# Will this change to a Trainium2 kernel pass its check?

The kernel runs 3 model parts in a row (nemotron, olmoe, olmo) on the 8 cores of one Trainium2 chip. It is written with Tile and Bass and kept as a source tree under src/, which a build step joins into one file. The check builds it, runs it in the instruction-level simulator with the race detector on, and compares the outputs with a reference. The source before the change passes.

## The change

~~~diff
--- a/src/nemotron/down.py
+++ b/src/nemotron/down.py
@@ -18,44 +18,50 @@
     if k % 2:
         return L.nc.scalar.activation(out=out, in_=ps, func=ACT.Copy, scale=scale)
     return times(L.nc, out, ps, scale)
-def products(L, banks, columns):
+def products(L, banks, columns, i):
+    for ps, column in zip(banks, columns):
+        L.nc.tensor.matmul(
+            ps[:], lhsT=L.hid[i][:, 0:NEXT_T], rhs=tile_of(L, i, column), start=i == 0, stop=i == FF_T - 1
+        )
+def products_below(L, banks, qs, i):
+    for ps, q in zip(banks, qs):
+        for h in range(2):
+            L.nc.tensor.matmul(
+                ps[64 * h : 64 * (h + 1), :], lhsT=L.hid[i][:, NEXT_T:T], rhs=tile_of(L, i, below_columns(h, q)),
+                start=i == 0, stop=i == FF_T - 1,
+            )
+def send_next(L):
+    tile, columns = L.sb.part.tile, range(0, NEXT_D, 512)
+    part = tile([NEXT_T, NEXT_D], BF16, "part_next")
+    L.part_below = tile([NEXT_T, 3, 512], BF16, "part_below")
+    L.part_right = tile([NEXT_T, 1024], BF16, "part_right")
+    banks, below = [L.ps("down") for _ in columns], [L.ps("down") for _ in range(2)]
     for i in range(FF_T):
-        for ps, column in zip(banks, columns):
-            L.nc.tensor.matmul(
-                ps[:], lhsT=L.hid[i][:, 0:NEXT_T], rhs=tile_of(L, i, column), start=i == 0, stop=i == FF_T - 1
-            )
-def products_below(L, banks, qs):
-    for i in range(FF_T):
-        for ps, q in zip(banks, qs):
-            for h in range(2):
-                L.nc.tensor.matmul(
-                    ps[64 * h : 64 * (h + 1), :], lhsT=L.hid[i][:, NEXT_T:T], rhs=tile_of(L, i, below_columns(h, q)),
-                    start=i == 0, stop=i == FF_T - 1,
-                )
-def send_next(L):
-    part, columns = L.sb.part.tile([NEXT_T, NEXT_D], BF16, "part_next"), range(0, NEXT_D, 512)
-    banks = [L.ps("down") for _ in columns]
-    products(L, banks, columns)
+        products(L, banks, columns, i)
+        if i < FF_T - 1:
+            products_below(L, below, (0, 1), i)
     for k, ps in enumerate(banks):
         move_out(L, k, by_columns(part)[:, k], ps[:], L.rstd_rows[:, 0:1])
     scatter_rows(L, L.parts[:], part[:])
     load_fourth(L, L.xchg.sent(L.parts))
-    L.part_below = L.sb.part.tile([NEXT_T, 3, 512], BF16, "part_below")
-    L.part_right = L.sb.part.tile([NEXT_T, 1024], BF16, "part_right")
-def below(L, qs):
-    banks = [L.ps("down") for _ in qs]
-    products_below(L, banks, qs)
-    for q, ps in zip(qs, banks):
+    products_below(L, below, (0, 1), FF_T - 1)
+    for q, ps in enumerate(below):
         move_out(L, q, L.part_below[:, q], ps[:], L.rstd_rows[:, 1:2])
-def right(L):
-    columns = (NEXT_D, NEXT_D + 512)
-    banks = [L.ps("down") for _ in columns]
-    products(L, banks, columns)
-    for k, ps in enumerate(banks):
-        move_out(L, k, by_columns(L.part_right)[:, k], ps[:], L.rstd_rows[:, 0:1])
-    scatter_rows(L, L.parts_right[:], L.part_right[:])
-def send_below(L):
-    below(L, (2,))
-    flat = lambda tile: tile[:].rearrange("p q c -> p (q c)")
-    L.xchg.scatter(flat(L.parts_below), flat(L.part_below), "R (h S a) f -> S (R h a) f", sizes={"h": 2})
+class Rest:
+    def __init__(self, L):
+        self.L, self.right, self.below = L, [L.ps("down") for _ in range(2)], [L.ps("down")]
+    def add_right(self, tiles):
+        for i in tiles:
+            products(self.L, self.right, (NEXT_D, NEXT_D + 512), i)
+    def add_below(self, tiles):
+        for i in tiles:
+            products_below(self.L, self.below, (2,), i)
+    def send(self):
+        L = self.L
+        for k, ps in enumerate(self.right):
+            move_out(L, k, by_columns(L.part_right)[:, k], ps[:], L.rstd_rows[:, 0:1])
+        scatter_rows(L, L.parts_right[:], L.part_right[:])
+        move_out(L, 1, L.part_below[:, 2], self.below[0][:], L.rstd_rows[:, 1:2])
+        flat = lambda tile: tile[:].rearrange("p q c -> p (q c)")
+        L.xchg.scatter(flat(L.parts_below), flat(L.part_below), "R (h S a) f -> S (R h a) f", sizes={"h": 2})
 
--- a/src/olmoe/attend.py
+++ b/src/olmoe/attend.py
@@ -9,11 +9,11 @@
 def make_room(L):
     L.st_every = L.sb.make.tile([N_CORES, 2 * T], F32, "st_every")
     return (L.st_every,)
-def attend(L):
+def start(L):
     load_rest(L)
     transpose_x(L)
     input_rms(L)
-    keep_warm(L, 3)
+def attend(L):
     L.ps_qk, L.ps_v = L.ps("qk", [T, 2, DC]), L.ps("v", [T, DC])
     L.st = L.sb.work.tile([T, 2], F32, "st")
     project(L, L.ps_qk[:, 0], "w_q")
--- a/src/schedule.py
+++ b/src/schedule.py
@@ -30,7 +30,6 @@
 from src.olmoe.overflow import overflow
 from src.olmoe.plan import BANKS as E_BANKS
 from src.olmoe.rows import TRANSFERS, make_room, rows, share
-WARM_X = 8
 WARM_X2 = 10
 def run(p):
     n = Layer(p, "nemotron", p.outs[0], N_BANKS, warm_cols=128)
@@ -61,16 +60,20 @@
     with n.xchg.block("sum", room, n_down.TRANSFERS + 1, own_sends=True):
         n_down.send_next(n)
         n_finish.own_centers(n, e.ownsel)
+        n_finish.open_next(n)
+        rest = n_down.Rest(n)
+        rest.add_right(range(3))
         enter("n.finish")
-        n_down.below(n, (0, 1))
-        n_finish.open_next(n)
         n_finish.sum_next(n, e.x, e.rowsel)
         e_loads.load_ahead(e)
         e_prepare.spread_input_gain(e)
-        n_down.right(n)
-        n_down.send_below(n)
-        keep_warm(e, WARM_X)
+        rest.add_right(range(3, 6))
+        rest.add_below(range(6))
         enter("e.attend")
+        e_attend.start(e)
+        rest.add_right(range(6, 9))
+        rest.add_below(range(6, 9))
+        rest.send()
         e_attend.attend(e)
 def olmoe(enter, n, e, o):
     n_finish.store_next(n, e.x)
~~~

## Review

The diff rewrites src/nemotron/down.py around L.ps("down") banks and a class Rest. This look opens src/schedule.py, the file of the third hunk, to ask in what order the two layers are built, which bank plans they get and what stands around the block with n_down.TRANSFERS.

~~~text
$ cat -n src/schedule.py | sed -n '1,80p'
1	from src.common.base import BF16
2	from src.common.layer import Layer
3	from src.common.pe import keep_warm
4	from src.nemotron import down as n_down
5	from src.nemotron import finish as n_finish
6	from src.nemotron import loads as n_loads
7	from src.nemotron.attend import attend as n_attend
8	from src.nemotron.config import NEXT_D, NEXT_T
9	from src.nemotron.plan import BANKS as N_BANKS
10	from src.nemotron.project import project as n_project
11	from src.nemotron.start import start as n_start
12	from src.nemotron.up import expand as n_expand
13	from src.olmo import finish as o_finish
14	from src.olmo import loads as o_loads
15	from src.olmo import prepare as o_prepare
16	from src.olmo import qkv as o_qkv
17	from src.olmo.config import B, D
18	from src.olmo.mlp import mlp
19	from src.olmo.plan import BANKS as O_BANKS
20	from src.olmo.project import project as o_project
21	from src.olmo.scores import all_scores, early_keys
22	from src.olmo.values import mix
23	from src.olmoe import attend as e_attend
24	from src.olmoe import finish as e_finish
25	from src.olmoe import loads as e_loads
26	from src.olmoe import prepare as e_prepare
27	from src.olmoe.down import down as e_down
28	from src.olmoe.experts import expand as e_expand
29	from src.olmoe.experts import gather as e_gather
30	from src.olmoe.overflow import overflow
31	from src.olmoe.plan import BANKS as E_BANKS
32	from src.olmoe.rows import TRANSFERS, make_room, rows, share
33	WARM_X = 8
34	WARM_X2 = 10
35	def run(p):
36	    n = Layer(p, "nemotron", p.outs[0], N_BANKS, warm_cols=128)
37	    e = Layer(p, "olmoe", p.outs[1], E_BANKS)
38	    o = Layer(p, "olmo", p.outs[2], O_BANKS)
39	    nemotron(p.arena.enter, n, e)
40	    olmoe(p.arena.enter, n, e, o)
41	    olmo(p.arena.enter, n, e, o, p)
42	def nemotron(enter, n, e):
43	    enter("n.start")
44	    n_start(n)
45	    enter("n.attend")
46	    n_attend(n)
47	    enter("n.project")
48	    sent = n_project(n)
49	    enter("n.up")
50	    n_loads.load_third(n, [sent])
51	    n.c.fill_rest()
52	    e_prepare.load_small_inputs(e)
53	    e_prepare.make_constants(e)
54	    n_finish.make_selectors(n)
55	    n_expand(n)
56	    enter("n.down")
57	    e_prepare.finish_constants(e)
58	    n_finish.fill_selectors(n)
59	    e.x = e.sb.x.tile([NEXT_T, NEXT_D], BF16, "e_x")
60	    room = (*n_down.make_room(n), e.x, *e_attend.make_room(e))
61	    with n.xchg.block("sum", room, n_down.TRANSFERS + 1, own_sends=True):
62	        n_down.send_next(n)
63	        n_finish.own_centers(n, e.ownsel)
64	        enter("n.finish")
65	        n_down.below(n, (0, 1))
66	        n_finish.open_next(n)
67	        n_finish.sum_next(n, e.x, e.rowsel)
68	        e_loads.load_ahead(e)
69	        e_prepare.spread_input_gain(e)
70	        n_down.right(n)
71	        n_down.send_below(n)
72	        keep_warm(e, WARM_X)
73	        enter("e.attend")
74	        e_attend.attend(e)
75	def olmoe(enter, n, e, o):
76	    n_finish.store_next(n, e.x)
77	    enter("e.rows")
78	    with e.xchg.block("rows", make_room(e), TRANSFERS, own_sends=True):
79	        rows(e)
80	        enter("e.share")
~~~

The order is printed: enter("n.finish") stands at line 64 and enter("e.attend") at line 73, and N_BANKS comes from src/nemotron/plan.py by line 9. The change holds "down" banks over both enters. Read that plan to ask which SBUF regions and PSUM banks nemotron has, and for which stages part lives.

~~~text
$ cat -n src/nemotron/plan.py | sed -n '1,70p'
1	from src.common.arena import LOW, MID, R1, R2, R3, SIDE, Span
2	from src.common.base import KIB
3	AREAS = {
4	    "w_up": Span(LOW, 54 * KIB, "n.start", "n.up"),
5	    "w_qkv": Span(SIDE, 30 * KIB, "n.start", "n.attend"),
6	    "w_o": Span(R3, 18 * KIB, "n.start", "n.project"),
7	    "w_down": Span(MID, 54 * KIB, "n.up", "n.down"),
8	    "x": Span(R2, 12 * KIB, "n.start", "n.attend"),
9	    "u": Span(LOW + 54 * KIB, 9984, "n.attend", "n.attend"),
10	    "work": Span(MID, 54 * KIB, "n.start", "n.project"),
11	    "mix_all": Span(MID + 54 * KIB, 9216, "n.attend", "n.project"),
12	    "x2_all": Span(LOW + 54 * KIB, 9216, "n.project", "n.up"),
13	    "norm2": Span(SIDE, 16 * KIB, "n.project", "n.up"),
14	    "tail": Span(SIDE + 24 * KIB, 8 * KIB, "n.project", "n.finish"),
15	    "part": Span(MID + 54 * KIB, 9216, "n.down", "n.finish"),
16	    "recv": Span(R3, 4096, "n.down", "n.finish"),
17	    "recv_late": Span(R2 + 6144, 5120, "n.down", "e.late"),
18	    "x2_rows": Span(R2, 6144, "n.project", "e.late"),
19	    "x_rows": Span(MID + 8 * KIB, 4096, "n.finish", "n.finish"),
20	    "late_rows": Span(R3 + 4096, 5120, "e.late", "e.finish"),
21	    "keep": Span(R1, 4096, "n.start", "e.late"),
22	}
23	BANKS = {
24	    "warm": 7, "warm_x": 6, "warm_mix": 2, "warm_x2": 6,
25	    "c_row": 6, "xT": (0, 1, 2, 3, 4, 5, 6), "b_a": 7, "tabs": 3, "rstd": 3, "rep": (0, 4),
26	    "kk": 7, "z": (5, 6, 4), "zv": 2, "kr": 2, "vp": 3, "gt": (1, 7, 3, 3),
27	    "s": (1, 0, 7), "pT": (1, 0, 7), "o": (5, 6, 3), "cb": 4,
28	    "gb2": 3, "x2": (3, 4, 6), "sums": 5, "x2_rows": (7, 0), "tot": 7,
29	    "up": (0, 1, 2, 5, 6), "down": (3, 4, 7, 6, 0, 1, 2, 5, 7), "c_own": 4, "sum": (4, 7, 6, 0), "late_sum": (5, 6, 7),
30	}
~~~

Line 31 of src/schedule.py imports E_BANKS from src/olmoe/plan.py, and e_attend.start runs while the new Rest still holds nemotron banks. Read that plan to ask which PSUM banks the olmoe names take and where the olmoe SBUF pools lie for the stages n.finish and e.attend.

~~~text
$ cat -n src/olmoe/plan.py | sed -n '1,70p'
1	from src.common.arena import LOW, MID, R1, R2, R3, R4, R5, R6, SIDE, Span
2	from src.common.base import KIB
3	AREAS = {
4	    "w_qkv": Span(SIDE, 24 * KIB, "n.down", "e.attend"),
5	    "w_o": Span(SIDE + 24 * KIB, 8 * KIB, "e.attend", "e.rows"),
6	    "half_0": Span(LOW, 64 * KIB, "n.down", "e.gather"),
7	    "gate_1": Span(MID, 32 * KIB, "e.rows", "e.expand"),
8	    "up_1": Span(MID + 32 * KIB, 32 * KIB, "e.share", "e.expand"),
9	    "w_down_ahead": Span(SIDE, 8 * KIB, "e.late", "e.down"),
10	    "w_down": Span(LOW, 56 * KIB, "e.expand", "e.down"),
11	    "x": Span(R4, 4096, "n.down", "e.share"),
12	    "x_work": Span(MID, 8 * KIB, "e.attend", "e.attend"),
13	    "work": Span(MID + 32 * KIB, 20 * KIB, "e.attend", "e.rows"),
14	    "part": Span(SIDE + 10 * KIB, 4096, "e.rows", "e.rows"),
15	    "x2_rows": Span(SIDE + 14 * KIB, 4096, "e.share", "e.share"),
16	    "x2": Span(R3, 4096, "e.attend", "e.gather"),
17	    "parts": Span(R3 + 4096, 4096, "e.attend", "e.share"),
18	    "hid_all": Span(SIDE + 8 * KIB, 4 * KIB, "e.gather", "e.down"),
19	    "full": Span(SIDE + 12 * KIB, 8 * KIB, "e.gather", "o.start"),
20	    "junk": Span(R4, 4096, "e.gather", "e.gather"),
21	    "late": Span(R2, 11 * KIB, "e.gather", "e.finish"),
22	    "y": Span(R2 + 11 * KIB, 1024, "e.down", "o.start"),
23	    "last": Span(SIDE + 20 * KIB, 2 * KIB, "e.down", "e.down"),
24	    "out": Span(R1, 4096, "e.finish", "o.start"),
25	    "over_weights": Span(SIDE + 8 * KIB, 24 * KIB, "e.overflow", "e.overflow"),
26	    "over": Span(R2, 12 * KIB, "e.overflow", "e.overflow"),
27	    "rows": Span(R4 + 4096, 5120, "n.up", "e.rows"),
28	    "make": Span(R6, 5984, "n.up", "e.share"),
29	    "const": Span(R5, 5632, "n.up", "e.finish"),
30	}
31	ATTENTION = ("ga", "xT", "g", "r", "st", "qkT", "s", "rn", "pT", "m")
32	ROWS = ("part", "gates", "gm", "slot", "put", "count", "x2")
33	EXPERTS = ("scales", "hidT", "last_rows", "by_token", "dn")
34	BANKS = {
35	    "warm": 7,
36	    "qk": 5, "v": 6, "turns": (0, 1, 2, 3, 4), **dict.fromkeys(ATTENTION + ROWS, "turns"),
37	    "over": (0, 1, 2, 3, 4), "over_out": 5,
38	    "gather": (1, 2, 3, 4), "gate": 0, "up": 5, "last": (6, 1),
39	    "tail": (2, 3, 4, 0, 1), **dict.fromkeys(EXPERTS, "tail"), "y": (5, 6),
40	}
~~~

The plans show "part" at MID plus 54 KiB living through n.finish by src/nemotron/plan.py:15, and w_down at MID through n.down by line 7, while olmoe "x_work" takes MID in e.attend. The last part of Rest now runs after enter("e.attend"). What does enter in src/common/arena.py, imported at line 1, close, and does it check any later access?

~~~text
$ cat -n src/common/arena.py | sed -n '1,80p'
1	from collections import Counter
2	from contextlib import contextmanager
3	from itertools import combinations
4	from types import SimpleNamespace
5	from typing import NamedTuple
6	from src.common.base import BF16, F32, KIB, bytes_of
7	from src.common.stages import STAGES
8	SBUF_BYTES = 212832
9	BANK_BYTES = 2 * KIB
10	LOW = 0
11	MID = 64 * KIB
12	SIDE = 128 * KIB
13	R0 = 160 * KIB
14	R1 = R0 + 2560
15	R2 = R1 + 4096
16	R3 = R2 + 12288
17	R4 = R3 + 9216
18	R5 = R4 + 9216
19	R6 = R5 + 5632
20	class Span(NamedTuple):
21	    at: int
22	    size: int
23	    first: str
24	    last: str
25	    def holds(self, stage):
26	        return STAGES.index(self.first) <= STAGES.index(stage) <= STAGES.index(self.last)
27	    def meets(self, other):
28	        bytes_meet = self.at < other.at + other.size and other.at < self.at + self.size
29	        return bytes_meet and (self.holds(other.first) or other.holds(self.first))
30	class Area:
31	    def __init__(self, arena, name, span):
32	        self.arena, self.name, self.span, self.next = arena, name, span, 0
33	    def tile(self, shape, dtype, name, at=None):
34	        start = self.next if at is None else at
35	        end = start + bytes_of(shape, dtype)
36	        self.next = max(self.next, end)
37	        assert end <= self.span.size, f"{self.name}: {name} ends {end - self.span.size} bytes too late"
38	        assert self.span.holds(self.arena.now), f"{self.name} is not there in {self.arena.now}"
39	        return self.arena.sbuf.tile(shape, dtype, name=name, offset=self.span.at + start)
40	    def slots(self, n, shape, dtype, name):
41	        for turn in range(1 << 30):
42	            yield self.tile(shape, dtype, name, at=turn % n * bytes_of(shape, dtype))
43	class Banks:
44	    def __init__(self, arena, plan):
45	        self.arena, self.plan, self.turns = arena, plan, Counter()
46	        for name in plan:
47	            assert isinstance(plan[name], int) or self._ring(name), f"{name} has no banks"
48	    def _ring(self, name):
49	        while isinstance(self.plan[name], str):
50	            name = self.plan[name]
51	        return name
52	    def __call__(self, name, shape=None, dtype=F32):
53	        ring = self._ring(name)
54	        bank = self.plan[ring]
55	        if not isinstance(bank, int):
56	            bank = bank[self.turns[ring] % len(bank)]
57	            self.turns[ring] += 1
58	        shape = shape or [128, BANK_BYTES // (2 if dtype == BF16 else 4)]
59	        return self.arena.psum.tile(shape, dtype, name=f"ps_{name}", offset=BANK_BYTES * bank)
60	class Arena:
61	    def __init__(self, sbuf, psum, plans):
62	        self.sbuf, self.psum, self.plans, self.now = sbuf, psum, plans, STAGES[0]
63	        spans = {f"{layer}.{name}": span for layer, plan in plans.items() for name, span in plan.items()}
64	        for name, span in spans.items():
65	            assert span.at % 32 == 0 and span.at + span.size <= SBUF_BYTES, f"{name} is outside SBUF"
66	        for (a, one), (b, other) in combinations(spans.items(), 2):
67	            assert not one.meets(other), f"{a} and {b} share bytes in one stage"
68	    def enter(self, stage):
69	        assert STAGES.index(stage) >= STAGES.index(self.now), f"{stage} comes before {self.now}"
70	        self.now = stage
71	    def areas(self, layer):
72	        return SimpleNamespace(**{k: Area(self, f"{layer}.{k}", span) for k, span in self.plans[layer].items()})
73	@contextmanager
74	def open_arena(tc, plans):
75	    with tc.tile_pool(name="sbuf", bufs=1) as sbuf, tc.psum_pool(name="psum", bufs=1) as psum:
76	        yield Arena(sbuf, psum, plans)
~~~

The new methods of Rest call products, move_out and scatter_rows. This look opens src/nemotron/down.py to ask which tiles tile_of returns for FF_T indices, and which buffers the scatters read.

~~~text
$ cat -n src/nemotron/down.py | sed -n '1,65p'
1	from src.common.base import ACT, BF16
2	from src.common.norms import times
3	from src.common.token_rows import by_columns, scatter_rows
4	from src.nemotron.config import FF_T, NEXT_D, NEXT_T, T
5	from src.nemotron.loads import load_fourth
6	TRANSFERS = 4
7	def make_room(L):
8	    L.parts = L.sb.recv.tile([NEXT_T, NEXT_D], BF16, "n_parts")
9	    L.parts_right = L.sb.recv_late.tile([NEXT_T, 1024], BF16, "parts_right")
10	    L.parts_below = L.sb.recv_late.tile([NEXT_T, 3, 512], BF16, "parts_below")
11	    return L.parts, L.parts_right, L.parts_below
12	def below_columns(h, q):
13	    return 1024 * h + 512 * q if q < 2 else NEXT_D + 512 * h
14	def tile_of(L, i, column):
15	    w, at = (L.w["w_down", 0], column) if column < NEXT_D else (L.w["w_down", 1], column - NEXT_D)
16	    return w[i][:, at : at + 512]
17	def move_out(L, k, out, ps, scale):
18	    if k % 2:
19	        return L.nc.scalar.activation(out=out, in_=ps, func=ACT.Copy, scale=scale)
20	    return times(L.nc, out, ps, scale)
21	def products(L, banks, columns):
22	    for i in range(FF_T):
23	        for ps, column in zip(banks, columns):
24	            L.nc.tensor.matmul(
25	                ps[:], lhsT=L.hid[i][:, 0:NEXT_T], rhs=tile_of(L, i, column), start=i == 0, stop=i == FF_T - 1
26	            )
27	def products_below(L, banks, qs):
28	    for i in range(FF_T):
29	        for ps, q in zip(banks, qs):
30	            for h in range(2):
31	                L.nc.tensor.matmul(
32	                    ps[64 * h : 64 * (h + 1), :], lhsT=L.hid[i][:, NEXT_T:T], rhs=tile_of(L, i, below_columns(h, q)),
33	                    start=i == 0, stop=i == FF_T - 1,
34	                )
35	def send_next(L):
36	    part, columns = L.sb.part.tile([NEXT_T, NEXT_D], BF16, "part_next"), range(0, NEXT_D, 512)
37	    banks = [L.ps("down") for _ in columns]
38	    products(L, banks, columns)
39	    for k, ps in enumerate(banks):
40	        move_out(L, k, by_columns(part)[:, k], ps[:], L.rstd_rows[:, 0:1])
41	    scatter_rows(L, L.parts[:], part[:])
42	    load_fourth(L, L.xchg.sent(L.parts))
43	    L.part_below = L.sb.part.tile([NEXT_T, 3, 512], BF16, "part_below")
44	    L.part_right = L.sb.part.tile([NEXT_T, 1024], BF16, "part_right")
45	def below(L, qs):
46	    banks = [L.ps("down") for _ in qs]
47	    products_below(L, banks, qs)
48	    for q, ps in zip(qs, banks):
49	        move_out(L, q, L.part_below[:, q], ps[:], L.rstd_rows[:, 1:2])
50	def right(L):
51	    columns = (NEXT_D, NEXT_D + 512)
52	    banks = [L.ps("down") for _ in columns]
53	    products(L, banks, columns)
54	    for k, ps in enumerate(banks):
55	        move_out(L, k, by_columns(L.part_right)[:, k], ps[:], L.rstd_rows[:, 0:1])
56	    scatter_rows(L, L.parts_right[:], L.part_right[:])
57	def send_below(L):
58	    below(L, (2,))
59	    flat = lambda tile: tile[:].rearrange("p q c -> p (q c)")
60	    L.xchg.scatter(flat(L.parts_below), flat(L.part_below), "R (h S a) f -> S (R h a) f", sizes={"h": 2})
~~~

The second hunk splits attend of src/olmoe/attend.py into start and attend, and src/olmoe/plan.py:36 gives a "turns" ring of banks 0 to 4 to the name xT. Which banks does transpose_x use?

~~~text
$ cat -n src/olmoe/attend.py | sed -n '1,75p'
1	from src.common.base import ACT, ALU, BF16, F32, N_CORES, bcast_lead
2	from src.common.norms import inverse_rms, inverse_sqrt, share_sums, square_sum, times, totals_along, totals_down
3	from src.common.pe import (
4	    accumulate, by_dve, in_banks, keep_warm, row_to_all, spread_rows, times_gain, transposed,
5	)
6	from src.common.softmax import exp_rows, normalize_rows
7	from src.olmoe.config import D, DC, HD, HL, KT, NEG, SCORE_SCALE, T
8	from src.olmoe.loads import load_rest
9	def make_room(L):
10	    L.st_every = L.sb.make.tile([N_CORES, 2 * T], F32, "st_every")
11	    return (L.st_every,)
12	def attend(L):
13	    load_rest(L)
14	    transpose_x(L)
15	    input_rms(L)
16	    keep_warm(L, 3)
17	    L.ps_qk, L.ps_v = L.ps("qk", [T, 2, DC]), L.ps("v", [T, DC])
18	    L.st = L.sb.work.tile([T, 2], F32, "st")
19	    project(L, L.ps_qk[:, 0], "w_q")
20	    row_sum(L, 0)
21	    project(L, L.ps_qk[:, 1], "w_k")
22	    row_sum(L, 1)
23	    rotation_tables(L)
24	    send_row_sums(L)
25	    rotate(L)
26	    project(L, L.ps_v[:], "w_v")
27	    value_rows(L)
28	    raw_scores(L)
29	    keep_warm(L, 8)
30	    norm_factors(L)
31	    keep_warm(L, 8)
32	    mix(L)
33	def transpose_x(L):
34	    L.xT = L.sb.x_work.tile([128, KT, T], BF16, "xT")
35	    columns = transposed(L, [L.x[:, k::KT] for k in range(KT)])
36	    in_banks(L, "xT", L.xT[:], 4, columns, BF16, times_gain(L, L.ga, 4))
37	def input_rms(L):
38	    L.rstd = L.sb.const.tile([T, 1], F32, "e_rstd")
39	    inverse_rms(L.nc, L.rstd[:], L.x[:], L.sb.x_work.tile([T, D], BF16, "sq_junk")[:], L.eps)
40	def project(L, out, name):
41	    accumulate(L.nc, out, zip((L.xT[:, i] for i in range(KT)), L.w[name]))
42	def rotation_tables(L):
43	    nc, work = L.nc, L.sb.work
44	    ps_g = L.ps("g", [T, 2 * DC])
45	    row_to_all(nc, ps_g[:], L.gqk_row[:].rearrange("o i c -> o (i c)"), L.c.ones[0:1])
46	    ps_r = L.ps("r", [T, 2, HD // 2])
47	    for i, name in enumerate(("cos", "sin")):
48	        spread_rows(nc, ps_r[:, i], L.rows[name][:].rearrange("a (j f) -> a j f", j=8), L.spread)
49	    cs = work.tile([T, 2, HD // 2], F32, "cs")
50	    nc.vector.tensor_copy(out=cs[:], in_=ps_r[:])
51	    shape = [T, 4 * HL, HD // 2]
52	    L.gc, L.gs = (work.tile(shape, F32, name) for name in ("gc", "gs"))
53	    g = ps_g[:].rearrange("p (n e) -> p n e", n=4 * HL)
54	    for out, i in ((L.gc, 0), (L.gs, 1)):
55	        nc.vector.tensor_tensor(out=out[:], in0=g, in1=bcast_lead(cs[:, i], 4 * HL), op=ALU.mult)
56	def row_sum(L, i):
57	    junk = L.sb.work.tile([T, DC], F32, f"st_junk{i}")
58	    square_sum(L.nc, L.st[:, i : i + 1], L.ps_qk[:, i], junk[:], scale=L.rstd[:])
59	def send_row_sums(L):
60	    ps = L.ps("st", [1, 2, T])
61	    for i in range(2):
62	        L.nc.tensor.matmul(ps[:, i], lhsT=L.st[:, i : i + 1], rhs=L.c.ident_f[:], start=True, stop=True)
63	    share_sums(L, L.st_every, ps[:].rearrange("o i t -> o (i t)"), L.sb.make, L.nc.scalar.copy)
64	def rotate(L):
65	    nc, work = L.nc, L.sb.work
66	    src = L.ps_qk[:].rearrange("p i c -> p (i c)")
67	    a, b = (work.tile([T, 2 * HL, 2, HD // 2], F32, f"rot_{n}") for n in "ab")
68	    for out, t in ((a, L.gc), (b, L.gs)):
69	        nc.vector.scalar_tensor_tensor(
70	            out=out[:].rearrange("p i w e -> p (i w e)"), in0=src, scalar=L.rstd[:],
71	            in1=t[:].rearrange("p n e -> p (n e)"), op0=ALU.mult, op1=ALU.mult,
72	        )
73	    L.qk = work.tile([T, 2 * HL, 2, HD // 2], BF16, "qk")
74	    nc.vector.tensor_tensor(out=L.qk[:, :, 0], in0=a[:, :, 0], in1=b[:, :, 1], op=ALU.subtract)
75	    nc.vector.tensor_tensor(out=L.qk[:, :, 1], in0=a[:, :, 1], in1=b[:, :, 0], op=ALU.add)
~~~

src/common/arena.py:68-70 show that enter checks the order of the stages and sets the stage name, and lines 52-59 that a ring hands out banks by count alone. Line 36 of src/olmoe/attend.py takes "xT" banks from "turns" while Rest may hold bank 2. Which calls draw "turns" or "sum" banks before it?

~~~text
$ grep -rnE '"(ga|sum|c_own|xT|down)"|def (in_banks|transposed|times_gain|spread_input_gain|open_next|sum_next|own_centers|keep_warm|load_fourth|load_rest|load_ahead|spread_rows|make_constants|finish_constants)|^(KT|FF_T|NEXT_D|NEXT_T|D|T|D, .*|T, .*)\b.* = ' src
src/nemotron/norm1.py:34:        ps = L.ps("xT")
src/nemotron/down.py:37:    banks = [L.ps("down") for _ in columns]
src/nemotron/down.py:46:    banks = [L.ps("down") for _ in qs]
src/nemotron/down.py:52:    banks = [L.ps("down") for _ in columns]
src/nemotron/config.py:2:T = 192
src/nemotron/config.py:3:D = 3072
src/nemotron/config.py:7:KT = D // 128
src/nemotron/config.py:9:FF_T = FF // N_CORES // 128
src/nemotron/config.py:19:NEXT_T, NEXT_D = 128, 2048
src/nemotron/start.py:27:def make_constants(L):
src/nemotron/plan.py:25:    "c_row": 6, "xT": (0, 1, 2, 3, 4, 5, 6), "b_a": 7, "tabs": 3, "rstd": 3, "rep": (0, 4),
src/nemotron/plan.py:29:    "up": (0, 1, 2, 5, 6), "down": (3, 4, 7, 6, 0, 1, 2, 5, 7), "c_own": 4, "sum": (4, 7, 6, 0), "late_sum": (5, 6, 7),
src/nemotron/finish.py:24:def own_centers(L, own):
src/nemotron/finish.py:25:    ps = L.ps("c_own", [SPREAD, 3])
src/nemotron/finish.py:30:    L.c_own = L.sb.keep.tile([SPREAD, 3], F32, "c_own")
src/nemotron/finish.py:37:def open_next(L):
src/nemotron/finish.py:38:    L.next_banks = [L.ps("sum", [SPREAD, 512]) for _ in range(4)]
src/nemotron/finish.py:40:def sum_next(L, x_next, rowsel):
src/nemotron/loads.py:61:def load_fourth(L, behind):
src/schedule.py:61:    with n.xchg.block("sum", room, n_down.TRANSFERS + 1, own_sends=True):
src/common/pe.py:19:def in_banks(L, name, out, size, fill, dtype=F32, move=None):
src/common/pe.py:32:def transposed(L, blocks, ident=None):
src/common/pe.py:41:def times_gain(L, gain, size):
src/common/pe.py:47:def spread_rows(nc, ps, rows, spread):
src/common/pe.py:49:def keep_warm(L, n, bank="warm", behind=None, each=lambda inst: inst):
src/olmoe/config.py:2:T = 128
src/olmoe/config.py:3:D = 2048
src/olmoe/config.py:14:KT = D // 128
src/olmoe/config.py:18:NEXT_T = 48
src/olmoe/rows.py:16:    L.xchg.settle("sum")
src/olmoe/plan.py:31:ATTENTION = ("ga", "xT", "g", "r", "st", "qkT", "s", "rn", "pT", "m")
src/olmoe/prepare.py:19:def make_constants(L):
src/olmoe/prepare.py:38:def finish_constants(L):
src/olmoe/prepare.py:42:def spread_input_gain(L):
src/olmoe/prepare.py:43:    ps = L.ps("ga", [128, KT])
src/olmoe/prepare.py:45:    L.ga = L.sb.const.tile([128, KT], F32, "ga")
src/olmoe/loads.py:28:def load_ahead(L):
src/olmoe/loads.py:36:def load_rest(L):
src/olmoe/attend.py:34:    L.xT = L.sb.x_work.tile([128, KT, T], BF16, "xT")
src/olmoe/attend.py:36:    in_banks(L, "xT", L.xT[:], 4, columns, BF16, times_gain(L, L.ga, 4))
(44 lines in all)
~~~

The list names src/nemotron/finish.py:38, where open_next draws four "sum" banks, which src/nemotron/plan.py:29 gives as 4, 7, 6, 0, and src/olmoe/prepare.py:43 draws "ga" from "turns". Rest draws down banks 2, 5 and 7 right after open_next. When does src/nemotron/finish.py last read its "sum" banks, and on which engines?

~~~text
$ cat -n src/nemotron/finish.py | sed -n '20,75p'
20	    for h, sel in enumerate(L.sel_below):
21	        nc.vector.tensor_copy(sel[:, LATE * h : LATE * (h + 1), 0], ident[0 : TR + LATE, TR : TR + LATE])
22	        own = L.own.part(ident, LATE)[0 : T - NEXT_T]
23	        nc.scalar.copy(out=L.own_late[:, LATE * h : LATE * (h + 1), 0:1], in_=own.unsqueeze(2))
24	def own_centers(L, own):
25	    ps = L.ps("c_own", [SPREAD, 3])
26	    late = dense(L.own_late), L.c_tok[0 : T - NEXT_T, 1:2]
27	    for k, pair in enumerate(((flat(own), L.c_tok[:, 0:1]), (dense(own), L.c_tok[:, 0:1]), late)):
28	        out = ps[0 : pair[0].shape[1], k : k + 1]
29	        accumulate(L.nc, out, [pair], start=k == 0, skip_group_check=True)
30	    L.c_own = L.sb.keep.tile([SPREAD, 3], F32, "c_own")
31	    L.nc.vector.tensor_copy(L.c_own[:, 0:1], ps[:, 0:1])
32	    L.nc.vector.tensor_copy(L.c_own[0:TR, 1:3], ps[0:TR, 1:3])
33	def move_out(L, k, out, ps, center):
34	    if k % 2:
35	        return L.nc.scalar.activation(out=out, in_=ps, func=ACT.Identity, bias=center)
36	    return L.nc.vector.tensor_scalar(out=out, in0=ps, scalar1=center, scalar2=None, op0=ALU.add)
37	def open_next(L):
38	    L.next_banks = [L.ps("sum", [SPREAD, 512]) for _ in range(4)]
39	    open_sums(L.nc, L.next_banks, lambda n: [(flat(L.sel_next), by_columns(L.x2_rows)[:, n])])
40	def sum_next(L, x_next, rowsel):
41	    rows = L.sb.x_rows.tile([SPREAD, NEXT_D], BF16, "x_rows")
42	    for n, ps in enumerate(L.next_banks):
43	        add_parts(L, ps, flat(rowsel), L.parts, by_columns(L.parts)[:, n])
44	        move_out(L, n, by_columns(rows)[:, n], ps[:], L.c_own[:, 0:1])
45	    gather_rows(L, x_next[:], rows)
46	    load_fifth(L, L.xchg.sent(x_next))
47	def make_late_room(L):
48	    L.right = L.nc.dram_tensor("n_right", [NEXT_T, D - NEXT_D], BF16)
49	    L.below = L.nc.dram_tensor("n_below", [T - NEXT_T, D], BF16)
50	    return L.right, L.below
51	def sum_rest(L, rowsel):
52	    nc, x2 = L.nc, by_columns(L.x2_rows)
53	    right = L.sb.late_rows.tile([TR, 1024], BF16, "right_rows")
54	    below = L.sb.late_rows.tile([TR, 3, 512], BF16, "below_rows")
55	    at = lambda h, q: below_columns(h, q) // 512
56	    for q in range(2):
57	        ps = L.ps("late_sum", [TR, 512])
58	        open_sums(nc, [ps], lambda _: [(dense(L.sel_next), x2[:, at(q, 2)])])
59	        add_parts(L, ps, dense(rowsel), L.parts_right, by_columns(L.parts_right)[:, q])
60	        move_out(L, q, by_columns(right)[:, q], ps[:], L.c_own[0:TR, 1:2])
61	    for q in range(3):
62	        ps = L.ps("late_sum", [TR, 512])
63	        open_sums(nc, [ps], lambda _: [(dense(L.sel_below[h]), x2[:, at(h, q)]) for h in range(2)])
64	        add_parts(L, ps, dense(rowsel), L.parts_below, L.parts_below[:, q])
65	        move_out(L, q, below[:, q], ps[:], L.c_own[0:TR, 2:3])
66	    L.rest = right, below
67	def send_rest(L):
68	    right, below = L.rest
69	    pieces = [(lambda r: L.right[TR * r : TR * (r + 1), :], right[:])]
70	    for h in range(2):
71	        rows, first = slice(LATE * h, LATE * (h + 1)), lambda r: L.below[LATE * r : LATE * (r + 1), :]
72	        place = lambda r, h=h: first(r)[:, 1024 * h : 1024 * (h + 1)]
73	        pieces.append((place, below[rows, 0:2].rearrange("p q c -> p (q c)")))
74	        place = lambda r, h=h: first(r)[:, NEXT_D + 512 * h : NEXT_D + 512 * (h + 1)]
75	        pieces.append((place, below[rows, 2]))
~~~

Lines 42-44 show that the last reads of the "sum" banks, 4, 7, 6, 0, are move_out on vector or scalar inside sum_next, which stands before add_below, though Rest draws bank 7 before it. The grep pointed to src/common/pe.py:19 for in_banks. How many banks does it draw for "xT", and which engine writes and empties each?

~~~text
$ cat -n src/common/pe.py | sed -n '1,64p'
1	from src.common.base import ACT, ALU, F32, bcast_mid
2	def accumulate(nc, out, pairs, start=True, stop=True, each=None, **how):
3	    pairs = list(pairs)
4	    for i, (lhsT, rhs) in enumerate(pairs):
5	        last = nc.tensor.matmul(
6	            out, lhsT=lhsT, rhs=rhs, start=start and i == 0, stop=stop and i == len(pairs) - 1, **how
7	        )
8	        if each:
9	            each(last)
10	    return last
11	def side_by_side(nc, out, width, pairs, start=True, stop=True):
12	    for i, (lhsT, rhs) in enumerate(pairs):
13	        nc.tensor.matmul(
14	            out[:, i * width : (i + 1) * width], lhsT=lhsT, rhs=rhs, start=start and i == 0, stop=stop,
15	            skip_group_check=True,
16	        )
17	def copy_by(nc, k):
18	    return nc.scalar.copy if k % 2 else nc.vector.tensor_copy
19	def in_banks(L, name, out, size, fill, dtype=F32, move=None):
20	    n = out.shape[1]
21	    for k, at in enumerate(range(0, n, size)):
22	        part = out[:, at : min(at + size, n)]
23	        ps = L.ps(name, list(part.shape), dtype)
24	        for i in range(part.shape[1]):
25	            fill(ps[:, i], at + i)
26	        if move:
27	            last = move(k, part, ps[:])
28	        else:
29	            last = copy_by(L.nc, k)(out=part, in_=ps[:])
30	        first = last if at == 0 else first
31	    return first
32	def transposed(L, blocks, ident=None):
33	    ident = L.c.ident[:] if ident is None else ident
34	    return lambda ps, i: L.nc.tensor.transpose(ps, blocks[i], ident)
35	def move_scaled(nc, k, out, ps, gain):
36	    if k % 2 == 0:
37	        return nc.vector.tensor_tensor(out=out, in0=ps, in1=bcast_mid(gain, out.shape[2]), op=ALU.mult)
38	    for j in range(out.shape[1]):
39	        last = nc.scalar.activation(out=out[:, j], in_=ps[:, j], func=ACT.Copy, scale=gain[:, j : j + 1])
40	    return last
41	def times_gain(L, gain, size):
42	    return lambda k, out, ps: move_scaled(L.nc, 0, out, ps, gain[:, size * k : size * (k + 1)])
43	def by_dve(L):
44	    return lambda _, out, ps: L.nc.vector.tensor_copy(out, ps)
45	def row_to_all(nc, ps, row, ones):
46	    nc.tensor.matmul(ps, lhsT=ones, rhs=row, start=True, stop=True)
47	def spread_rows(nc, ps, rows, spread):
48	    accumulate(nc, ps, ((spread[:, j], rows[:, j]) for j in range(8)))
49	def keep_warm(L, n, bank="warm", behind=None, each=lambda inst: inst):
50	    if not n:
51	        return
52	    nc, zeros, cols = L.nc, L.c.zeros, L.warm_cols
53	    ps = L.ps(bank)
54	    if behind is not None:
55	        k = behind.shape[0]
56	        each(nc.tensor.matmul(ps[:, :8], lhsT=zeros[:k, :128], rhs=behind, start=True, stop=True))
57	    for _ in range(n):
58	        last = nc.tensor.matmul(ps[:, 0:cols], lhsT=zeros[:, 0:128], rhs=zeros[:, 0:cols], start=True, stop=True)
59	    return last
~~~

Lines 19-31 draw one bank per part, so KT over 4, 2048/128/4, gives four "xT" banks of the five in "turns", filled by tensor.transpose and emptied by vector. Whether bank 2 is among them depends on the turns drawn earlier. Which draws stand in src/olmoe, in prepare.py and loads.py above all?

~~~text
$ grep -rnE '[. ]ps\(|in_banks\(' src/olmoe
src/olmoe/down.py:7:    ps_y = [L.ps("y", [T, HALF]) for _ in range(2)]
src/olmoe/down.py:14:        ps = L.ps("dn", [128, DT])
src/olmoe/down.py:24:    ps = L.ps("dn", [128, DT])
src/olmoe/down.py:40:    ps = L.ps("last_rows", [128, 4, 128], BF16)
src/olmoe/down.py:47:    ps = L.ps("by_token", [128, 4, T])
src/olmoe/experts.py:13:    L.ps_g, L.ps_u = (L.ps(name, [128, F]) for name in ("gate", "up"))
src/olmoe/experts.py:14:    L.ps_last = [L.ps("last", [128, F // 2]) for _ in range(2)]
src/olmoe/experts.py:29:    banks, move = [L.ps("gather", [128, 4, 128]) for _ in range(4)], times_gain(L, L.gm, 4)
src/olmoe/experts.py:75:    in_banks(L, "hidT", L.hidT[:], 2, transposed(L, [hid[:, k::4] for k in range(4)]), BF16)
src/olmoe/routing.py:7:    ps = L.ps("gates", [T, X])
src/olmoe/routing.py:18:    ps = L.ps("slot", [T, n])
src/olmoe/routing.py:35:    in_banks(L, "put", L.put[:], TEAM, transposed(L, blocks), BF16, by_dve(L))
src/olmoe/routing.py:40:    ps = L.ps("count", [1, 8 * X])
src/olmoe/routing.py:53:    ps = L.ps("scales", [128, XC + 1])
src/olmoe/overflow.py:20:    in_banks(L, "over", hT[:], 4, columns, F32, times_gain(L, L.gm, 4))
src/olmoe/overflow.py:33:    ps_o = L.ps("over_out", [T, DT])
src/olmoe/overflow.py:37:            ps = L.ps("over", [T, F])
src/olmoe/overflow.py:45:        in_banks(L, "over", hidT[:], 4, transposed(L, [hid[:, i::4] for i in range(4)]), BF16, by_dve(L))
src/olmoe/rows.py:25:    banks = [L.ps("x2", [SPREAD, 512]) for _ in range(4)]
src/olmoe/rows.py:34:    in_banks(L, "part", by_columns(part), 1, columns)
src/olmoe/prepare.py:43:    ps = L.ps("ga", [128, KT])
src/olmoe/prepare.py:48:    ps = L.ps("gm", [128, 2, 8])
src/olmoe/attend.py:17:    L.ps_qk, L.ps_v = L.ps("qk", [T, 2, DC]), L.ps("v", [T, DC])
src/olmoe/attend.py:36:    in_banks(L, "xT", L.xT[:], 4, columns, BF16, times_gain(L, L.ga, 4))
src/olmoe/attend.py:44:    ps_g = L.ps("g", [T, 2 * DC])
src/olmoe/attend.py:46:    ps_r = L.ps("r", [T, 2, HD // 2])
src/olmoe/attend.py:60:    ps = L.ps("st", [1, 2, T])
src/olmoe/attend.py:84:    in_banks(L, "qkT", qkT[:], 2 * HL, transposed(L, blocks), BF16, by_dve(L))
src/olmoe/attend.py:85:    L.ps_s = L.ps("s", [T, HL, T])
src/olmoe/attend.py:89:    ps = L.ps("rn", [T, T + 1])
src/olmoe/attend.py:114:    in_banks(L, "pT", pT[:], HL, transposed(L, [p[:, h] for h in range(HL)]), BF16, by_dve(L))
src/olmoe/attend.py:115:    ps_m = L.ps("m", [HD, HL, T])
~~~

The list adds one possible earlier "turns" draw, "gm" at src/olmoe/prepare.py:48, to "ga" at line 43; so "xT" takes banks 1 to 4 or 2, 3, 4, 0, and bank 2 in either case. How does Tile treat a new tile at the offset of one still used later: by waits on release, a cycle, or no check?

~~~text
$ grep -rnE 'overlap.*(tile|alloc|offset)|(tile|alloc|slot|pool).*(overlap|deadlock|released|cycle)|[Dd]eadlock|(last|later) (use|access|read).*(tile|slot)' docs
(library or docs, not printed)
~~~

The docs grep pointed to docs/trainium-docs/programming-models/02-tile.md, lines 48 and 62: tiles placed with offset= may overlap, a first write waits on tiles written earlier on its bytes, and an instruction with one such tile as input and another on the same bytes as output stops the build; the wording was cut off. This look asks what the rule says where the earlier tile is used again after the later one's first write.

~~~text
$ cat -n docs/trainium-docs/programming-models/02-tile.md | sed -n '44,72p'
(library or docs, not printed)
~~~

Line 48 of that page says, of tiles placed with offset=, that a tile's first write waits for the last use of tiles written earlier on its bytes. By that rule the bank 2 transposes wait for rest.send(), written behind them. Open: whether the scheduler may reorder the tensor engine, and where hid and the w_down tiles lie. What does the check report?

## Verdict

1. The change keeps Rest's accumulators open until rest.send(), past e_attend.start: those of Rest.right from before sum_next, that of Rest.below from after it. Before, n_down.right and send_below filled and emptied their banks before attend.
2. "down" gives 3, 4, 7, 6 to send_next, 0 and 1 to below, then 2 and 5 to Rest.right and 7 to Rest.below (src/nemotron/plan.py:29).
3. Bank 7: open_next draws it for "sum" before Rest does, but sum_next reads it (src/nemotron/finish.py:42-44) before add_below writes it. The wait rule covers this.
4. Bank 2: transpose_x draws four banks of "turns" (0 to 4). At most "ga" and "gm" precede it (src/olmoe/prepare.py:43, 48), so it takes 1 to 4 or 2, 3, 4, 0. Bank 2 is included (src/olmoe/plan.py:36, src/common/arena.py:52-59).
5. The Tile rule makes that transpose wait for the last use of Rest.right[0], which is move_out in rest.send(). This needs add_right(range(6, 9)), written after the transposes on the tensor engine. In written order each waits for the other.
6. SBUF: x_work at MID and olmoe w_o at SIDE plus 24 KiB meet the nemotron w_down and tail areas. The placement of hid and the w_down tiles was not read, so this stays open.
7. Also open: a reordering scheduler could lift the last products ahead. Bank 2 weighs most, and a deadlock is likely.

Forecast: deadlock.

## The check

~~~text
tile_stack_nemotron_olmoe_olmo_b.py: 51 modules, 2784 lines
E   concourse.bass_interp.DeadlockException: Deadlock detected!
E   Tile wo_0_1841 (needed by I-5907, InstRemoteWaitInc from src/common/stream.py:31) is waiting for a slot of tag 'offset=155648 bytes=8192 bufs=1 align_bytes=32' of pool 'sbuf' (bufs=1); live tiles on the bytes of that tag's free slots: hid6_1306, hid7_1307, hid8_1308.
E   Tile ps_xT_1865 (needed by I-1866, InstMatmult from src/common/pe.py:34) is waiting for a slot of tag 'offset=4096 bytes=2048 bufs=1 align_bytes=32' of pool 'psum' (bufs=1); all of that tag's slots are held by ps_down_1765.
E   If the tiles on a line above must be live at the same time, raise bufs= for their tag or give some of them another tag.
E   If tiles on the same bytes must be live at the same time, give one of them other bytes, for example with offset= or a larger ring window.
Core 0 deadlocked waiting for tile slot wo_0_1841 (space=SB, bytes=1048576, tag=Some("offset=155648 bytes=8192 bufs=1 align_bytes=32_sbuf_95")) in I-5907
Core 0 deadlocked waiting for tile slot ps_xT_1865 (space=PSUM, bytes=262144, tag=Some("offset=4096 bytes=2048 bufs=1 align_bytes=32_psum_98")) in I-1866
(cores stuck: [0]; every core's waits and its program are in check.log)
1 failed
~~~

## Finding the cause

The message names two waits: ps_xT_1865 on bank 2, offset 4096, held by ps_down_1765, and wo_0_1841 on the bytes of hid6 to hid8. Whether start meets w_down bytes too was left open. Where does src/nemotron/loads.py place the two w_down halves, and what do load_fourth and its neighbours load?

~~~text
$ cat -n src/nemotron/loads.py | sed -n '1,80p'
1	from src.common.base import BF16, F32, N_CORES
2	from src.common.stream import Load, cut
3	from src.nemotron.config import D, FF_T, HEADS, KT, NEXT_D, ROT, T, TH, TQ, XB, XC
4	def by_partition(w):
5	    return w.rearrange("(b p c) f -> p b c f", b=XB, p=128)
6	def load_inputs(L, make_identities, ones_under):
7	    nc, ins, work = L.nc, L.ins, L.sb.work
8	    L.g1 = work.tile([128, KT], BF16, "g1")
9	    g_a = ins["g_a"][:].rearrange("(b p c) -> p b c", b=XB, p=128)
10	    L.stream.small("n_gain", [Load(L.g1, g_a, L.g1[:].rearrange("p (b c) -> p b c", b=XB))])
11	    L.x = [L.sb.x.tile([TH + 1, 2, D // XB], BF16, f"x{b}") for b in range(XB)]
12	    L.b_row = work.tile([128, D // XB], BF16, "b_row")
13	    nc.vector.memset(L.b_row[:].bitcast(F32), 0.0)
14	    make_identities(L)
15	    ones = [ones_under(L, 0, nc.vector), ones_under(L, 1, nc.gpsimd)]
16	    x = ins["x"].rearrange("(a p) (b f) -> b p a f", p=TH, b=XB)
17	    for b in range(XB):
18	        L.stream.single(Load(L.x[b], x[b], L.x[b][0:TH]), ones)
19	    L.trig = work.tile([2 * TQ, T // TQ, ROT], BF16, "trig")
20	    loads = [Load(L.b_row, ins["b_a"][:].rearrange("(b f) -> b f", b=XB), L.b_row[0:XB])]
21	    for i, name in enumerate(("cos", "sin")):
22	        loads.append(Load(L.trig, ins[name].rearrange("(q s) f -> q s f", q=TQ), L.trig[i * TQ : (i + 1) * TQ]))
23	    L.stream.small("n_vectors", loads)
24	def k_q_v(L):
25	    loads = []
26	    for name, n in (("w_k", XC), ("w_q", 4), ("w_v", XC)):
27	        for b in range(XB):
28	            some, slices = cut(L.sb.w_qkv, f"{name}{b}", by_partition(L.ins[name])[:, b], [n] * (XC // n))
29	            loads += some
30	            L.w.setdefault(name, []).extend(slices)
31	    return loads
32	def out_proj(L):
33	    wo = L.ins["w_o"].rearrange("(r h p) f -> h p r f", r=N_CORES, h=HEADS)
34	    loads, L.w["w_o"] = zip(*(cut(L.sb.w_o, f"wo{h}", wo[h], [N_CORES]) for h in range(HEADS)))
35	    return sum(loads, [])
36	def norm2_gains(L):
37	    names = ("g_m", "b_m")
38	    L.gb2_rows = [L.sb.work.tile([KT, 128], BF16, f"{name}_rows") for name in names]
39	    return [Load(t, L.ins[name][:].rearrange("(k p) -> k p", p=128)) for t, name in zip(L.gb2_rows, names)]
40	def up_proj(L, n, lo, hi):
41	    wu = L.ins["w_up"].rearrange("(r n p) f -> n p r f", r=N_CORES, n=3)
42	    loads, slices = cut(L.sb.w_up, f"wu{n}_{lo}", wu[n][:, lo:hi], [hi - lo])
43	    L.w["w_up"] |= {(n, r): one for r, one in zip(range(lo, hi), slices)}
44	    return loads
45	def down_proj(L, g):
46	    wd = L.ins["w_down"].rearrange("(i p) f -> p i f", p=128)
47	    columns, tiles = (slice(NEXT_D, D), [3, 3, 3]) if g else (slice(0, NEXT_D), [3, 3, 2, 1])
48	    loads, L.w["w_down", g] = cut(L.sb.w_down, f"wd{g}", wd[:, :, columns], tiles)
49	    return loads
50	def load_first(L):
51	    L.w = {"w_up": {}}
52	    L.stream.load("n_first", k_q_v(L) + out_proj(L) + up_proj(L, 0, 0, 2) + up_proj(L, 0, 2, 4))
53	    L.stream.load("n_gains", norm2_gains(L))
54	def load_second(L):
55	    L.stream.load("n_second", up_proj(L, 0, 4, 6) + up_proj(L, 0, 6, 7), L.xchg.sent(L.mix_all[1].tile))
56	def load_third(L, behind):
57	    cuts = [(0, 7, 8)] + [(n, r, r + 2) for n in (1, 2) for r in range(0, N_CORES, 2)]
58	    loads = sum([up_proj(L, *one) for one in cuts] + [down_proj(L, g) for g in range(2)], [])
59	    L.stream.load("n_third", loads[:-2], behind)
60	    L.last_loads = loads[-2:]
61	def load_fourth(L, behind):
62	    L.stream.load("n_fourth", L.last_loads[:1], behind)
63	def load_fifth(L, behind):
64	    L.stream.load("n_fifth", L.last_loads[1:], behind)
~~~

src/nemotron/loads.py:45-64 put both halves in sb.w_down in order, with three chunks of three tiles for the right columns; load_fourth and load_fifth bring the last two. The message names src/common/stream.py:31 for the waiting wo tile. On which engine does that instruction sit?

~~~text
$ cat -n src/common/stream.py | sed -n '1,75p'
1	from typing import Any, NamedTuple
2	from src.common.base import BF16, KIB
3	from src.common.order import hold, let_go
4	BESIDE = 2 * KIB
5	class Load(NamedTuple):
6	    tile: Any
7	    source: Any
8	    part: Any = None
9	    piece: int | None = None
10	    def start(self, queue):
11	        kw = {} if self.piece is None else {"max_dma_last_dim": self.piece}
12	        return queue.dma_start(out=self.tile[:] if self.part is None else self.part, in_=self.source, **kw)
13	def cut(area, name, source, sizes, piece=None):
14	    loads, slices, at = [], [], 0
15	    for n in sizes:
16	        tile = area.tile([source.shape[0], n, *source.shape[2:]], BF16, f"{name}_{at}")
17	        loads.append(Load(tile, source[:, at : at + n], piece=piece))
18	        slices += [tile[:, i] for i in range(n)]
19	        at += n
20	    return loads, slices
21	def rows_of(weight, k):
22	    return weight.rearrange("(p k) n -> p k n", k=k)
23	class Stream:
24	    LANES = 8
25	    def __init__(self, tc):
26	        self.tc, self.nc = tc, tc.nc
27	        self.lanes = [tc.alloc_semaphore(f"lane{k}") for k in range(self.LANES)]
28	        self.loads, self.last = 0, {}
29	    def load(self, name, loads, after=()):
30	        done, count = {}, {}
31	        with self.tc.tile_critical(name=f"load_{name}", done=done) as section:
32	            for load in loads:
33	                lane = self.lanes[self.loads % self.LANES]
34	                self.loads += 1
35	                if before := count.get(lane, 0):
36	                    self.nc.sync.wait_ge(lane, before)
37	                count[lane] = before + 16
38	                load.start(self.nc.sync).then_inc(lane, 16)
39	                done[lane, count[lane]] = [load.tile]
40	                self.last[lane] = load.tile
41	        for one in after:
42	            hold(self.tc, section, one, "DMA engines reserved for an exchange")
43	    def single(self, load, beside):
44	        inst = load.start(self.nc.sync)
45	        for one in beside:
46	            let_go(self.tc, inst, one, "they write other partitions")
47	    def small(self, name, loads):
48	        sem = self.tc.alloc_semaphore(f"small_{name}")
49	        tiles = list({id(load.tile): load.tile for load in loads}.values())
50	        with self.tc.tile_critical(name=f"small_{name}", done={(sem, 16 * len(loads)): tiles}):
51	            for load in loads:
52	                load.start(self.nc.scalar).then_inc(sem, 16)
53	    def landed(self):
54	        return list(self.last.values())
~~~

load_rest at src/olmoe/loads.py:36, named by the earlier grep, precedes transpose_x in the new start, and the message shows its wo tile waiting for hid6 to hid8. Which loads does load_rest issue, and behind what, and what does load_ahead leave to it?

~~~text
$ cat -n src/olmoe/loads.py | sed -n '1,60p'
1	from src.common.stream import cut, rows_of
2	from src.olmoe.config import HL, KT, XC, XT
3	AHEAD = 2
4	def qkv_loads(L, names):
5	    loads = []
6	    for n in names:
7	        some, L.w[n] = cut(L.sb.w_qkv, n, rows_of(L.ins[n], KT), [KT])
8	        loads += some
9	    return loads
10	def out_loads(L):
11	    loads, L.w["w_o"] = cut(L.sb.w_o, "wo", L.ins["w_o"].rearrange("(h p) c -> p h c", h=HL), [HL])
12	    return loads
13	def half_loads(L, c, name):
14	    area = {(1, "w_gate"): L.sb.gate_1, (1, "w_up"): L.sb.up_1}.get((c, name), L.sb.half_0)
15	    loads = []
16	    for e in range(XC):
17	        half = L.ins[name][e].rearrange("(c p j) f -> c p j f", c=2, j=8)[c]
18	        some, L.w[name, e, c] = cut(area, f"{name}{e}_{c}", half, [8])
19	        loads += some
20	    return loads
21	def down_loads(L, area, experts):
22	    loads = []
23	    for x in experts:
24	        some, rows = cut(area, f"wd{x}", rows_of(L.ins["w_down"][x], 4), [4] if x < XT - 1 else [2, 2])
25	        loads += some
26	        L.w["w_down"].append(rows)
27	    return loads
28	def load_ahead(L):
29	    L.w = {}
30	    L.stream.load("e_ahead", qkv_loads(L, ("w_q", "w_k", "w_v")) + half_loads(L, 0, "w_gate"))
31	def load_down_ahead(L):
32	    L.w["w_down"] = []
33	    L.stream.load("e_down_ahead", down_loads(L, L.sb.w_down_ahead, range(AHEAD)))
34	def load_down(L):
35	    L.stream.load("e_down", down_loads(L, L.sb.w_down, range(AHEAD, XT)))
36	def load_rest(L):
37	    L.stream.load("e_rest", out_loads(L) + half_loads(L, 0, "w_up"))
~~~

A cure may give Rest banks that the xT ring never takes, so the other drawers of nemotron banks matter. The earlier look at src/nemotron/finish.py showed c_own, sum and late_sum. Which lines of src draw the nemotron warm banks or call keep_warm between open_next and rest.send()?

~~~text
$ grep -rnE 'keep_warm\(|ps\("(warm|late_sum|sum|down|c_own)|"warm' src
src/nemotron/norm1.py:41:            keep_warm(L, 5, "warm_x")
src/nemotron/down.py:38:    banks, below = [L.ps("down") for _ in columns], [L.ps("down") for _ in range(2)]
src/nemotron/down.py:52:        self.L, self.right, self.below = L, [L.ps("down") for _ in range(2)], [L.ps("down")]
src/nemotron/start.py:16:    keep_warm(L, 76)
src/nemotron/start.py:18:    keep_warm(L, 6)
src/nemotron/project.py:26:    keep_warm(L, 26)
src/nemotron/project.py:36:    sums = L.ps("sums")
src/nemotron/plan.py:24:    "warm": 7, "warm_x": 6, "warm_mix": 2, "warm_x2": 6,
src/nemotron/up.py:9:    keep_warm(L, 44, "warm_x2")
src/nemotron/finish.py:25:    ps = L.ps("c_own", [SPREAD, 3])
src/nemotron/finish.py:38:    L.next_banks = [L.ps("sum", [SPREAD, 512]) for _ in range(4)]
src/nemotron/finish.py:57:        ps = L.ps("late_sum", [TR, 512])
src/nemotron/finish.py:62:        ps = L.ps("late_sum", [TR, 512])
src/nemotron/attend.py:144:    keep_warm(L, 4, "warm_mix")
src/nemotron/attend.py:147:    keep_warm(L, 4, "warm_mix")
src/nemotron/attend.py:150:    keep_warm(L, 4, "warm_mix")
src/nemotron/attend.py:153:    keep_warm(L, 4, "warm_mix")
src/nemotron/attend.py:156:    keep_warm(L, 10, "warm_mix")
src/schedule.py:91:    keep_warm(e, WARM_X2)
src/common/pe.py:49:def keep_warm(L, n, bank="warm", behind=None, each=lambda inst: inst):
src/olmoe/experts.py:22:    keep_warm(L, 46)
src/olmoe/experts.py:49:            keep_warm(L, wait)
src/olmoe/rows.py:27:    keep_warm(L, 14)
src/olmoe/plan.py:35:    "warm": 7,
src/olmoe/attend.py:29:    keep_warm(L, 8)
src/olmoe/attend.py:31:    keep_warm(L, 8)
src/olmo/project.py:14:    keep_warm(L, WARM_PARTS)
src/olmo/project.py:16:    keep_warm(L, WARM_X1)
src/olmo/plan.py:23:SHORT = ("xt", "v", "t", "kt", "et", "hidt", "warm")
src/olmo/finish.py:15:    keep_warm(L, WARM_Z)
src/olmo/finish.py:30:    tiles = [L.ps("sum", [128, 128]) for _ in range(2)]
~~~

The printed part of the message names ps_xT_1865 twice and ps_down_1765 once. The whole output is in check.log. Which further lines of check.log name ps_down, ps_xT, wo_0 or hid tiles, and do they show the transposes or the products that stand waiting on the tensor engine?

~~~text
$ grep -rnE 'ps_down_|ps_xT_|wo_0_|hid[678]_|ps_sum_' check.log
28865:Core 0 deadlocked waiting for tile slot wo_0_1841 (space=SB, bytes=1048576, tag=Some("offset=155648 bytes=8192 bufs=1 align_bytes=32_sbuf_95")) in instruction I-5907
28866:Core 0 deadlocked waiting for tile slot ps_xT_1865 (space=PSUM, bytes=262144, tag=Some("offset=4096 bytes=2048 bufs=1 align_bytes=32_psum_98")) in instruction I-1866
30920:I-1848:  SP DMACopy out=[sym_ap(wo_0_1841)] in=[sym_ap(olmoe_w_o)] queue=qSPDynamicHW mode=Copy oob_is_err=True cce_op=AluOpType.bypass single_packet=False ant_dge_precooked=True  update:S[lane2]+=16 layer=timed_kernel
33517:I-5627:  PE Matmult out=[sym_ap(ps_sum_5623)] in=[sym_ap(z_all_4603), sym_ap(ident_104)] start_tensor_calc=True stop_tensor_calc=False tile_size=(64, 64) tile_position=(0, 0)  layer=timed_kernel
33518:I-5628:  PE Matmult no_sync_deps=[I-5627] out=[sym_ap(ps_sum_5624)] in=[sym_ap(z_all_4603), sym_ap(ident_104)] start_tensor_calc=True stop_tensor_calc=False tile_size=(64, 64) tile_position=(0, 64)  layer=timed_kernel
33519:I-5629:  PE Matmult no_sync_deps=[I-5628] out=[sym_ap(ps_sum_5623)] in=[sym_ap(z_all_4603), sym_ap(ident_104)] start_tensor_calc=False stop_tensor_calc=False tile_size=(64, 64) tile_position=(0, 0)  layer=timed_kernel
33520:I-5630:  PE Matmult no_sync_deps=[I-5629] out=[sym_ap(ps_sum_5624)] in=[sym_ap(z_all_4603), sym_ap(ident_104)] start_tensor_calc=False stop_tensor_calc=False tile_size=(64, 64) tile_position=(0, 64)  layer=timed_kernel
33521:I-5631:  PE Matmult no_sync_deps=[I-5630] out=[sym_ap(ps_sum_5623)] in=[sym_ap(z_all_4603), sym_ap(ident_104)] start_tensor_calc=False stop_tensor_calc=False tile_size=(64, 64) tile_position=(0, 0)  layer=timed_kernel
33522:I-5632:  PE Matmult no_sync_deps=[I-5631] out=[sym_ap(ps_sum_5624)] in=[sym_ap(z_all_4603), sym_ap(ident_104)] start_tensor_calc=False stop_tensor_calc=False tile_size=(64, 64) tile_position=(0, 64)  layer=timed_kernel
33523:I-5633:  PE Matmult no_sync_deps=[I-5632] out=[sym_ap(ps_sum_5623)] in=[sym_ap(z_all_4603), sym_ap(ident_104)] start_tensor_calc=False stop_tensor_calc=False tile_size=(64, 64) tile_position=(0, 0)  layer=timed_kernel
33524:I-5634:  PE Matmult no_sync_deps=[I-5633] out=[sym_ap(ps_sum_5624)] in=[sym_ap(z_all_4603), sym_ap(ident_104)] start_tensor_calc=False stop_tensor_calc=False tile_size=(64, 64) tile_position=(0, 64)  layer=timed_kernel
33525:I-5635:  PE Matmult no_sync_deps=[I-5634] out=[sym_ap(ps_sum_5623)] in=[sym_ap(z_all_4603), sym_ap(ident_104)] start_tensor_calc=False stop_tensor_calc=False tile_size=(64, 64) tile_position=(0, 0)  layer=timed_kernel
33526:I-5636:  PE Matmult no_sync_deps=[I-5635] out=[sym_ap(ps_sum_5624)] in=[sym_ap(z_all_4603), sym_ap(ident_104)] start_tensor_calc=False stop_tensor_calc=False tile_size=(64, 64) tile_position=(0, 64)  layer=timed_kernel
[cut]
~~~

Check.log line 30920 shows the wo load on SP, and line 28866 shows I-1866, the matmult of src/common/pe.py:34, waiting for the tile on bank 2. No keep_warm draws a bank between open_next and rest.send(). Does the build pass once Rest accumulates in banks 5, 6 and 7, outside the xT ring?

The message names ps_xT_1865 at PSUM offset 4096, bank 2, held by ps_down_1765. In src/nemotron/plan.py:29 the seventh "down" draw is bank 2, which Rest.__init__ gives to right[0]. The changed schedule runs e_attend.start between add_right(range(3, 6)) and add_right(range(6, 9)). Its in_banks draws bank 2 from "turns" for a transpose (I-1866 on PE). That transpose waits for the move_out in rest.send(), which needs the last three products, behind it on PE. The wo tile waits for hid6 to hid8, which the same products read, so it follows from the first wait. The patch puts Rest.right in banks 5 and 6. Bank 6 was a "sum" bank that stays in use through sum_next, so "sum" takes bank 3, which send_next has emptied by then.

~~~diff
--- a/src/nemotron/plan.py
+++ b/src/nemotron/plan.py
@@ -26,6 +26,6 @@
     "kk": 7, "z": (5, 6, 4), "zv": 2, "kr": 2, "vp": 3, "gt": (1, 7, 3, 3),
     "s": (1, 0, 7), "pT": (1, 0, 7), "o": (5, 6, 3), "cb": 4,
     "gb2": 3, "x2": (3, 4, 6), "sums": 5, "x2_rows": (7, 0), "tot": 7,
-    "up": (0, 1, 2, 5, 6), "down": (3, 4, 7, 6, 0, 1, 2, 5, 7), "c_own": 4, "sum": (4, 7, 6, 0), "late_sum": (5, 6, 7),
+    "up": (0, 1, 2, 5, 6), "down": (3, 4, 7, 6, 0, 1, 5, 6, 7), "c_own": 4, "sum": (4, 7, 3, 0), "late_sum": (5, 6, 7),
 }
 
~~~

The build likely finds an order, because the xT transposes no longer share a bank with an open accumulator and the wo load waits for products that can run. The run then likely passes with the outputs unchanged. The remaining risk is an exchange order that was not read.

~~~text
tile_stack_nemotron_olmoe_olmo_b.py: 51 modules, 2784 lines
Relative error of output 0 in the simulator: 6.171e-03
Relative error of output 1 in the simulator: 7.143e-03
Relative error of output 2 in the simulator: 8.827e-03
1 passed
~~~

## Why

Tile's scheduler stopped the first build: ps_xT_1865, on PSUM bank 2, waited for ps_down_1765. The "down" ring in src/nemotron/plan.py gave that bank to Rest.right[0], and transpose_x drew it from the "turns" ring in src/olmoe/plan.py. Its tensor-engine transposes are written before add_right(range(6, 9)) and rest.send(), whose move_out was the last use of Rest.right[0]: a cycle in written order. With Rest.right on banks 5 and 6, and "sum" on 3 in place of 6, the check passed. That patch left the wo load ahead of the last products on hid6 to hid8, so this overlap alone did not stop the build. The two ring edits were not run apart.

In these runs, xT transposes on bank 2 failed between a "down" accumulator's products on that bank, and held after its move_out or with the accumulator elsewhere.

Read before the verdict: src/schedule.py:1-80, src/nemotron/plan.py:1-70, src/olmoe/plan.py:1-70, src/common/arena.py:1-80, src/nemotron/down.py:1-65, src/olmoe/attend.py:1-75, src/nemotron/finish.py:20-75, src/common/pe.py:1-64, docs/trainium-docs/programming-models/02-tile.md:44-72.
